# Will this change to a Trainium2 kernel pass its check?

The kernel runs 3 model parts in a row (aimv2, helium, llama1b) on the 8 cores of one Trainium2 chip. It is written with Tile and Bass and kept as a source tree under src/, which a build step joins into one file. The check builds it, runs it in the instruction-level simulator with the race detector on, and compares the outputs with a reference. The source before the change passes.

## The change

~~~diff
--- a/src/aimv2/stages.py
+++ b/src/aimv2/stages.py
@@ -5,12 +5,14 @@
 from src.common import norms, pe
 from src.helium import angles, fold
 from src.helium import loads as h_loads
+from src.llama1b import cache
 from src.llama1b import loads as l_loads
 def attention(K):
     with K.section("aimv2_attention") as (nc, A, L, W, R):
         nc.scalar.preload_act_table_set(norms.TABLES)
         loads.first(nc, A, W, K.ins, K.table)
         norms.constants(nc, A, L)
+        cache.constants(nc, A, L)
         loads.output(nc, A, W, K.ins, 0)
         K.pid = nc.sync.partition_id()
         loads.second(nc, A, W, K.ins, K.pid)
@@ -19,12 +21,13 @@
         h_loads.small(nc, A, W, K.ins)
         l_loads.small(nc, A, W, K.ins)
         loads.choice(nc, A, W, K.table, K.pid)
+        h_loads.raw("q", (0,))(nc, A, W, K.ins)
         front.run(nc, A, L, W, R)
     K.X.move(K.A["a_mixS"][:, :, :], K.A["a_mixT"][:, :], "mix", rearrange="R e (S t) -> S e R t", sizes=dict(R=8, S=8, t=64))
 def output(K):
+    K.resume("mix", h_loads.raw("q", (1,)), h_loads.raw("k"), loads.fourth)
     with K.section("helium_twice") as (nc, A, L, W, R):
         angles.twice(nc, A, L, W)
-    K.resume("mix", h_loads.raw("q"), h_loads.raw("k"))
     K.warm(12)
     with K.section("aimv2_output") as (nc, A, L, W, R):
         n = projection.residual(nc, A, L, W, R)
@@ -38,7 +41,7 @@
         L.ends(A, pe="a_wo a_mixS a_sq ones consts", act="a_xrT a_x1 a_sq a_rs eps", dve="a_xrT a_x1 a_xg a_g a_rs")
     for c in range(3):
         K.X.move(K.A[f"a_hmT{c}"][:, :, :, :], K.A[f"a_hm{c}"][:, :, :], repeat="R p k t -> S p R k t")
-    K.resume("last", loads.fourth, h_loads.raw("v"), h_loads.output(0, 1))
+    K.resume("last", h_loads.raw("v"), h_loads.output(0, 1, 2))
     with K.section("helium_fold_q") as (nc, A, L, W, R):
         fold.gains(nc, A, L, W)
         fold.chunks(nc, A, L, W, "q", range(6))
@@ -71,13 +74,14 @@
         for name in names:
             at = closing.reduce(nc, A, L, R, name)
             if c < 2:
-                s = closing.squares(nc, A, L, name, at)
-        if c < 2:
-            closing.factor(nc, A, L, R, c, s)
-        L.ends(A, pe="consts")
+                closing.squares(nc, A, L, name, at)
+        L.ends(A, pe="consts", act=f"a_ysq{c}" if c < 2 else "")
     if c < 2:
         K.X.move(K.A[f"a_yT{c}"][:, :, :, :], K.A[f"a_y{c}"][:, :, :], repeat="R p k t -> S p R k t")
-        K.X.move(K.A[f"a_yrsA{c}"][:, :, :], K.A[f"a_yrs{c}"][:, :], repeat="R p t -> S p R t")
+def factor(K, c):
+    with K.section(f"aimv2_factor{c}") as (nc, A, L, W, R):
+        closing.factor(nc, A, L, R, c, 0)
+    K.X.move(K.A[f"a_yrsA{c}"][:, :, :], K.A[f"a_yrs{c}"][:, :], repeat="R p t -> S p R t")
 def rows(K):
     K.X.settle("parts")
     for c in range(3):
--- a/src/helium/loads.py
+++ b/src/helium/loads.py
@@ -2,10 +2,10 @@
     W.load("h_g2", ins["helium_g_a"][:].rearrange("(c p k) -> p c k", c=2, k=8))
     for c, name in enumerate(("helium_cos", "helium_sin")):
         W.load("h_cs", ins[name][:, :].rearrange("(p i) e -> p i e", i=3), part=A["h_cs"][:, c, :, :], key=("h_cs", c))
-def raw(name):
+def raw(name, halves=(0, 1)):
     def load(nc, A, W, ins):
         parts = 2 if name == "q" else 1
-        for c in range(2):
+        for c in halves:
             for h in range(parts):
                 ks = slice(8 // parts * h, 8 // parts * (h + 1))
                 W.load("h_w" + name, ins["helium_w_" + name][c * 1024:(c + 1) * 1024, :].rearrange("(p k) m -> p k m", k=8)[:, ks, :],
--- a/src/helium/qkv.py
+++ b/src/helium/qkv.py
@@ -10,21 +10,26 @@
         out = A.f32(bank)[:, c * w:(c + 1) * w].rearrange("p (i r t) -> p r i t", r=8, t=16)
         last = pe.group(nc, out, ((A[name][:, k, at:at + 128], y[:, :, k, :].rearrange("p r (i t) -> p r i t", t=16)) for k in range(8)))
     return bank, L.pe.up(last)
-def run(nc, A, L, R, part):
+def first(nc, A, L, R, part):
+    cs = rope.tables(nc, A, L, R, part, rope.factors(nc, A, L, R, part))
+    bank, n = product(nc, A, L, R, part, 0)
+    L.dve.hold(nc.vector, cs)
+    d = rope.products(nc, A, L, part, bank, n, 0, 2)
+    R.free(bank, L.dve)
+    L.ends(A, pe="h_fq h_fk", dve=f"h_csT h_csr{part}")
+    return d
+def second(nc, A, L, R, part, d=0):
     w = 128 * (1 + part)
-    (kq, n0), (qv, n1) = (product(nc, A, L, R, part, first) for first in (0, 2))
-    L.dve.hold(nc.vector, rope.tables(nc, A, L, part, rope.factors(nc, A, L, R, part)))
-    d0 = rope.products(nc, A, L, part, kq, n0, 0, 2)
-    R.free(kq, L.dve)
-    d1 = rope.products(nc, A, L, part, qv, n1, 2, 3)
+    bank, n = product(nc, A, L, R, part, 2)
+    rope.sums(nc, A, L, R, part, 0, 2, d)
+    d = rope.products(nc, A, L, part, bank, n, 2, 3)
     v = A[f"h_vb{part}"][:, :]
-    n = L.dve.up(nc.vector.tensor_tensor(out=v, in0=A.f32(qv)[:, w:2 * w], in1=A[f"h_rs{part}"][:, :], op=ALU.mult))
-    R.free(qv, L.dve)
-    for a, b, at in ((0, 2, d0), (2, 3, d1)):
-        rope.sums(nc, A, L, R, part, a, b, at)
+    n = L.dve.up(nc.vector.tensor_tensor(out=v, in0=A.f32(bank)[:, w:2 * w], in1=A[f"h_rs{part}"][:, :], op=ALU.mult))
+    R.free(bank, L.dve)
+    rope.sums(nc, A, L, R, part, 2, 3, d)
     L.dve.hold(nc.tensor, n)
     evac.turned(nc, A, L, R, "act", [v[:, i * 128:(i + 1) * 128] for i in range(1 + part)], consts.get(A, "ident"),
                 128, 128, A["h_v"][:, part:2 * part + 1, :], "p (i e) -> p i e", e=128)
-    L.ends(A, pe=f"a_yT{part} h_fq h_fk h_fv h_qc{part} h_vb{part} consts", act="h_qr h_v",
-           dve=f"h_csT h_rs{part} h_csr{part} h_qc{part} h_vb{part}")
+    L.ends(A, pe=f"a_yT{part} h_fq h_fv h_qc{part} h_vb{part} consts", act="h_qr h_v",
+           dve=f"h_rs{part} h_csr{part} h_qc{part} h_vb{part}")
 
--- a/src/helium/rope.py
+++ b/src/helium/rope.py
@@ -1,20 +1,24 @@
 from concourse import mybir
 from src.common import consts, evac, pe
 ALU = mybir.AluOpType
-def factors(nc, A, L, R, part):
+def factors(nc, A, L, R, part, owners=slice(0, 8)):
     w, bank = 128 * (1 + part), R.take(nc.tensor)
-    out = A.f32(bank)[:, 0:w]
-    n = L.pe.up(nc.tensor.matmul(out.rearrange("p (i r t) -> p r i t", r=8, t=16), A["row1"][:, :],
-                                 A[f"a_yrsA{part}"][:, :, :].rearrange("p r (i t) -> p r i t", t=16), start=True, stop=True))
+    view = A.f32(bank)[:, 0:w].rearrange("p (i r t) -> p r i t", r=8, t=16)
+    row = A[f"a_yrsA{part}"][:, :, :].rearrange("p r (i t) -> p r i t", t=16)
+    n = L.pe.up(nc.tensor.matmul(view[:, owners, :, :], A["row1"][:, :], row[:, owners, :, :], start=True, stop=True))
     L.pe.last(A[f"a_yrsA{part}"], A["row1"])
-    return evac.leave(nc, A, L, R, "dve", bank, n, A[f"h_rs{part}"][:, :], out)[1]
-def tables(nc, A, L, part, at, some=None):
-    L.dve.hold(nc.vector, at)
-    first, here = 128 * part, some or slice(0, 128 * (1 + part))
-    rs, w = A[f"h_rs{part}"][:, here], here.stop - here.start
-    return L.dve.up(nc.vector.tensor_tensor(
+    return bank, n
+def tables(nc, A, L, R, part, factors, here=None):
+    bank, n = factors
+    first, here = 128 * part, here or slice(0, 128 * (1 + part))
+    rs, w = A.f32(bank)[:, here], here.stop - here.start
+    L.pe.hold(nc.vector, n)
+    n = L.dve.up(nc.vector.tensor_tensor(
         out=A[f"h_csr{part}"][:, :, here], in0=A["h_csT"][:, :, first + here.start:first + here.stop],
         in1=rs.unsqueeze(1).to_broadcast((128, 2, w)), op=ALU.mult))
+    L.dve.up(nc.vector.tensor_copy(out=A[f"h_rs{part}"][:, here], in_=rs))
+    R.free(bank, L.dve)
+    return n
 def products(nc, A, L, part, bank, at, a, b):
     w = 128 * (1 + part)
     L.pe.hold(nc.vector, at)
--- a/src/helium/scout.py
+++ b/src/helium/scout.py
@@ -4,15 +4,18 @@
 ALU = mybir.AluOpType
 def project(nc, A, L, R):
     y, banks = A["a_yT0"], [R.take(nc.tensor) for _ in range(2)]
-    for bank, name, at, first, step in ((0, "h_fk", 0, 0, 1), (0, "h_fq", 0, 32, 2), (0, "h_fq", 128, 48, 2), (1, "h_fv", 0, 0, 1)):
+    def some(bank, name, at, first, step):
         out = A.f32(banks[bank])[:, first:first + 32 // step].rearrange("p (r t) -> p r t", r=2)
-        last = pe.group(nc, out, ((A[name][:, k, at:at + 128], y[:, 0:2, k, step - 1::step]) for k in range(8)))
-        if at or bank:
-            L.pe.up(last)
+        return pe.group(nc, out, ((A[name][:, k, at:at + 128], y[:, 0:2, k, step - 1::step]) for k in range(8)))
+    some(0, "h_fk", 0, 0, 1)
+    some(0, "h_fq", 0, 32, 2)
+    n = L.pe.up(some(0, "h_fq", 128, 48, 2))
+    rs = rope.factors(nc, A, L, R, 0, slice(0, 2))
+    v = L.pe.up(some(1, "h_fv", 0, 0, 1))
     L.ends(A, pe="a_yT0 h_fq h_fk h_fv")
-    return banks, (L.pe.n - 1, L.pe.n)
-def rotate(nc, A, L, R, banks, at):
-    n = rope.tables(nc, A, L, 0, rope.factors(nc, A, L, R, 0), slice(0, 32))
+    return banks, (n, v), rs
+def rotate(nc, A, L, R, banks, at, rs):
+    n = rope.tables(nc, A, L, R, 0, rs, slice(0, 32))
     L.pe.hold(nc.vector, at[0])
     L.dve.hold(nc.vector, n)
     x, cs = A.f32(banks[0]), A["h_csr0"]
@@ -52,8 +55,12 @@
     lane.hold(nc.tensor, n)
     evac.product(nc, A, L, R, "dve", [(A["s_v"][:, :], A["s_pT"][:, :])], 128, 32, A["h_scout"][:, :, :].rearrange("p h t -> p (h t)"))
     L.dve.last(A["h_scout"])
+def touch(nc, A, L):
+    for name in ("h_csr0", "h_rs0", "s_qc", "s_qr", "s_vb", "s_p", "s_pT", "s_stat"):
+        t = A[name]
+        L.dve.up(nc.vector.memset(t[:, 0:1, 0:1] if len(t.shape) == 3 else t[:, 0:1], 0.0))
+        L.dve.last(t)
 def run(nc, A, L, R):
-    banks, at = project(nc, A, L, R)
-    attend(nc, A, L, R, *rotate(nc, A, L, R, banks, at))
+    attend(nc, A, L, R, *rotate(nc, A, L, R, *project(nc, A, L, R)))
     L.ends(A, pe="s_qc s_qr s_vb s_v s_p s_pT consts", act="s_v s_p s_stat", dve="s_qc s_qr s_vb s_p s_pT s_stat h_csr0 h_csT h_rs0")
 
--- a/src/helium/stages.py
+++ b/src/helium/stages.py
@@ -8,7 +8,17 @@
     K.X.move(K.A["h_scoutA"][:, :, :, :], K.A["h_scout"][:, :, :], repeat="R p h t -> S p R h t")
 def project(K, p):
     with K.section(f"helium_qkv{p}") as (nc, A, L, W, R):
-        qkv.run(nc, A, L, R, p)
+        qkv.second(nc, A, L, R, p, qkv.first(nc, A, L, R, p))
+def project_first(K):
+    with K.section("helium_kq1") as (nc, A, L, W, R):
+        qkv.first(nc, A, L, R, 1)
+        L.ends(A, pe="a_yT1", dve="h_rs1 h_qc1")
+def project_second(K):
+    with K.section("helium_qv1") as (nc, A, L, W, R):
+        qkv.second(nc, A, L, R, 1)
+def touch(K):
+    with K.section("helium_touch") as (nc, A, L, W, R):
+        scouting.touch(nc, A, L)
 def scores(K, i):
     with K.section(f"helium_scores{i}") as (nc, A, L, W, R):
         attention.exponents(nc, A, L, R, i, attention.scores(nc, A, L, R, i))
--- a/src/llama1b/stages.py
+++ b/src/llama1b/stages.py
@@ -4,9 +4,6 @@
 from src.llama1b import project as projections
 from src.llama1b import rope
 from src.llama1b import scores as scoring
-def constants(K):
-    with K.section("llama1b_constants") as (nc, A, L, W, R):
-        cache.constants(nc, A, L)
 def pairs(K, which, halves=(0, 1)):
     with K.section("llama1b_pairs") as (nc, A, L, W, R):
         for c in halves:
--- a/src/schedule.py
+++ b/src/schedule.py
@@ -12,40 +12,42 @@
                 a_plan.RECEIVED + h_plan.RECEIVED + l_plan.RECEIVED)
     with K.exchanges():
         aimv2.attention(K)
-        llama.constants(K)
         aimv2.output(K)
         aimv2.up(K, 0, ((("q", (6,)),), (("q", (7,)),), (("k", (0, 1)),)))
         aimv2.down(K, "0", (("k", (2, 3)),))
-        K.resume("parts", h_loads.output(2, 3), l_loads.weights("k", "v"))
-        aimv2.up(K, 1, ((("k", (4, 5)),), (("k", (6, 7)),), (("v", (0, 1)),)))
+        K.resume("parts", h_loads.output(3), l_loads.weights("k", "v"))
+        aimv2.up(K, 1, ((("k", (4, 5, 6)),), (("k", (7,)), ("v", (0, 1))), (("v", (2, 3, 4)),)))
         aimv2.close(K, 0)
-        aimv2.down(K, "10", (("v", (2, 3)),))
-        aimv2.down(K, "11", (("v", (4, 5, 6, 7)),))
+        aimv2.down(K, "10")
+        aimv2.factor(K, 0)
+        aimv2.down(K, "11", (("v", (5, 6, 7)),))
+        helium.touch(K)
         K.resume("parts", l_loads.weights("q"))
+        aimv2.up(K, 2, ((), (), ()))
         helium.scout(K)
         aimv2.close(K, 1)
+        aimv2.down(K, "2")
+        aimv2.factor(K, 1)
         llama.tables(K)
-        aimv2.up(K, 2, ((), (), ()))
         helium.residual(K, (0,))
         helium.answer(K)
         K.resume("last", l_loads.cache("K"), l_loads.cache("V"), l_loads.output)
-        aimv2.down(K, "2")
         helium.project(K, 0)
-        llama.gain(K)
         helium.scores(K, 0)
         helium.divide(K, 0)
-        llama.pairs(K, "K")
         helium.turn_weights(K, 0)
         helium.mix(K, 0)
+        helium.project_first(K)
+        llama.gain(K)
         helium.send(K, 0)
         llama.project(K)
-        helium.project(K, 1)
+        helium.project_second(K)
+        llama.pairs(K, "K")
         llama.keys(K, range(0, 8))
-        aimv2.close(K, 2)
         llama.place(K)
+        llama.scores(K)
         for i in (1, 2):
             helium.scores(K, i)
-        llama.scores(K)
         helium.divide(K, 1)
         helium.turn_weights(K, 1)
         llama.exponents(K)
@@ -60,6 +62,7 @@
         helium.mix(K, 2)
         helium.send(K, 2)
         llama.mix(K)
+        aimv2.close(K, 2)
         helium.residual(K, (1, 2))
         llama.output(K)
         helium.output(K, 0)
~~~

## Review

The diff rewrites project and rotate in src/helium/scout.py, moves the call of rope.factors, which takes a third PSUM bank, from rotate to project, and adds touch, which writes column 0 of eight tiles early. In the source before the change, which waits order the PSUM reads of rotate, and when are the banks freed?

~~~text
$ cat -n src/helium/scout.py | sed -n '1,60p'
1	from concourse import mybir
2	from src.common import consts, evac, pe, softmax
3	from src.helium import rope
4	ALU = mybir.AluOpType
5	def project(nc, A, L, R):
6	    y, banks = A["a_yT0"], [R.take(nc.tensor) for _ in range(2)]
7	    for bank, name, at, first, step in ((0, "h_fk", 0, 0, 1), (0, "h_fq", 0, 32, 2), (0, "h_fq", 128, 48, 2), (1, "h_fv", 0, 0, 1)):
8	        out = A.f32(banks[bank])[:, first:first + 32 // step].rearrange("p (r t) -> p r t", r=2)
9	        last = pe.group(nc, out, ((A[name][:, k, at:at + 128], y[:, 0:2, k, step - 1::step]) for k in range(8)))
10	        if at or bank:
11	            L.pe.up(last)
12	    L.ends(A, pe="a_yT0 h_fq h_fk h_fv")
13	    return banks, (L.pe.n - 1, L.pe.n)
14	def rotate(nc, A, L, R, banks, at):
15	    n = rope.tables(nc, A, L, 0, rope.factors(nc, A, L, R, 0), slice(0, 32))
16	    L.pe.hold(nc.vector, at[0])
17	    L.dve.hold(nc.vector, n)
18	    x, cs = A.f32(banks[0]), A["h_csr0"]
19	    L.dve.up(nc.vector.tensor_tensor(out=A["s_qc"][:, :, 0:32], in0=x[:, 0:32].unsqueeze(1).to_broadcast((128, 2, 32)),
20	                                     in1=cs[:, :, 0:32], op=ALU.mult))
21	    n = L.dve.up(nc.vector.tensor_tensor(
22	        out=A["s_qc"][:, :, 32:64].rearrange("p c (h t) -> p c h t", h=2),
23	        in0=x[:, 32:64].rearrange("p (h t) -> p h t", h=2).unsqueeze(1).to_broadcast((128, 2, 2, 16)),
24	        in1=cs[:, :, 1:32:2].unsqueeze(2).to_broadcast((128, 2, 2, 16)), op=ALU.mult))
25	    R.free(banks[0], L.dve)
26	    L.pe.hold(nc.vector, at[1])
27	    v = L.dve.up(nc.vector.tensor_tensor(out=A["s_vb"][:, :], in0=A.f32(banks[1])[:, 0:32], in1=A["h_rs0"][:, 0:32], op=ALU.mult))
28	    R.free(banks[1], L.dve)
29	    bank = R.take(nc.tensor)
30	    out = A.f32(bank)[:, 0:64]
31	    L.dve.hold(nc.tensor, n)
32	    n = L.pe.up(pe.group(nc, out, ((consts.get(A, m), A["s_qc"][:, c, :]) for c, m in enumerate(("ident", "swap")))))
33	    L.dve.hold(nc.tensor, v)
34	    v = evac.turned(nc, A, L, R, "act", [A["s_vb"][:, :]], consts.get(A, "ident"), 32, 128, A["s_v"][:, :])
35	    return evac.leave(nc, A, L, R, "dve", bank, n, A["s_qr"][:, :], out), v
36	def attend(nc, A, L, R, at, v):
37	    st, p, ident = A["s_stat"], A["s_p"], consts.get(A, "ident", 32)[:, 0:32]
38	    at[0].hold(nc.tensor, at[1])
39	    bank = R.take(nc.tensor)
40	    s = A.f32(bank)[0:32, 0:32]
41	    n = L.pe.up(pe.group(nc, s, ((A["s_qr"][:, 32:64], A["s_qr"][:, 0:32]), (ident, consts.get(A, "scout", 32)))))
42	    L.pe.hold(nc.vector, n)
43	    m = softmax.peak(nc, L, s, st[:, 0:1])
44	    L.dve.last(A.banks[bank])
45	    n = softmax.exponents(nc, L, s, p[:, :], st[:, 0:1], st[:, 1:2], m)
46	    R.free(bank, L.act)
47	    L.act.hold(nc.vector, n)
48	    softmax.inverse(nc, L, st[:, 1:2], st[:, 2:3])
49	    L.dve.hold(nc.tensor, softmax.weigh(nc, L, p[:, :], st[:, 2:3]))
50	    lane, n = evac.turned(nc, A, L, R, "dve", [p[:, :]], ident, 32, 32, A["s_pT"][:, :])
51	    v[0].hold(nc.tensor, v[1])
52	    lane.hold(nc.tensor, n)
53	    evac.product(nc, A, L, R, "dve", [(A["s_v"][:, :], A["s_pT"][:, :])], 128, 32, A["h_scout"][:, :, :].rearrange("p h t -> p (h t)"))
54	    L.dve.last(A["h_scout"])
55	def run(nc, A, L, R):
56	    banks, at = project(nc, A, L, R)
57	    attend(nc, A, L, R, *rotate(nc, A, L, R, banks, at))
58	    L.ends(A, pe="s_qc s_qr s_vb s_v s_p s_pT consts", act="s_v s_p s_stat", dve="s_qc s_qr s_vb s_p s_pT s_stat h_csr0 h_csT h_rs0")
~~~

The lines showed that rotate holds at[0] and at[1] before it reads banks 0 and 1 and frees both on dve, and that run ends the scout tiles per lane; touch now calls L.dve.last on eight of those tiles before any reader. The helpers L.up, hold, last and ends, and R.take and R.free, come from src/common; what do lanes.py's own lines do with counts and last accesses?

~~~text
$ cat -n src/common/lanes.py | sed -n '1,80p'
1	from contextlib import contextmanager
2	class Lane:
3	    def __init__(self, home, name):
4	        self.home, self.sem, self.n, self.seen = home, home.tc.alloc_semaphore(name), 0, {}
5	    def up(self, ins, by=1):
6	        ins.then_inc(self.sem, by)
7	        self.n += by
8	        return self.n
9	    def hold(self, engine, n):
10	        if n > self.seen.get(engine.engine, 0):
11	            engine.wait_ge(self.sem, n)
12	            self.seen[engine.engine] = n
13	    def last(self, *tensors):
14	        self.home.done.setdefault((self.sem, self.n), []).extend(t[:] for t in tensors)
15	class Lanes:
16	    def __init__(self, tc, loads):
17	        self.tc, self.done = tc, None
18	        self.pe, self.act, self.dve, self.pool = (Lane(self, n) for n in ("pe", "act", "dve", "pool"))
19	        self.loads = [Lane(self, f"load{i}") for i in range(loads)]
20	    def engine(self, nc, on):
21	        return (nc.vector, self.dve) if on == "dve" else (nc.scalar, self.act)
22	    def ends(self, A, **names):
23	        for lane, text in names.items():
24	            if text:
25	                getattr(self, lane).last(*(A[name] for name in text.split()))
26	    @contextmanager
27	    def section(self, name):
28	        lanes = [self.pe, self.act, self.dve, self.pool, *self.loads]
29	        for lane in lanes:
30	            lane.n, lane.seen = 0, {}
31	        self.done = {}
32	        with self.tc.tile_critical(name=name, done=self.done):
33	            yield
34	            for lane in lanes:
35	                if lane.n:
36	                    self.done.setdefault((lane.sem, lane.n), [])
37	        self.done = None
~~~

The lines showed that counts restart per section, hold waits for the count given unless the engine has held as much already, and last files tiles under the lane's current count. In the diff tables returns the count of h_csr and copies h_rs one count later, while line 27 of scout.py reads h_rs0 on nc.vector; do the docs say whether two instructions of one engine need a semaphore between write and read?

~~~text
$ grep -rnE '[Ss]ame[- ]engine|same queue|in[- ]order|pipelin|race detect|own engine|drain' docs
(library or docs, not printed)
~~~

The grep pointed to docs/trainium-docs/engines/02-vector-engine.md, lines 325 to 354: the drain that follows each DVE op is no protection for a DVE read of what the op just before it wrote (measured on trn2, relaxed ordering, no semaphore), and, in a model that the page says no vendor document describes, a held instruction waits at its start for all earlier Vector instructions to finish. The pair at stake is the h_rs0 tensor_copy in tables and the s_vb multiply in rotate; is that pair reported?

~~~text
$ cat -n docs/trainium-docs/engines/02-vector-engine.md | sed -n '311,360p'
(library or docs, not printed)
~~~

Line 325 showed, for stale reads measured on trn2 between consecutive DVE operations with no semaphore under the default relaxed ordering, that a semaphore, one DVE operation in between or strict ordering removes them, and that in raw Bass the semaphore is the kernel's to write; the lines read do not say whether the detector reports such a pair. That decides the h_rs0 copy against line 27 of scout.py; where in lib does the race detector set its rule for two accesses of one engine?

~~~text
$ grep -rnE '[Rr]ace.?[Dd]etect.*(engine|order|same)|same.engine.*(race|order|RAW|hazard|read)|(class|def) .*[Rr]ace' lib/concourse
(library or docs, not printed)
~~~

The grep pointed to lib/concourse/race_detector.pyi, classes at lines 41 to 54 and RaceDetector at 112, but showed no rule. Open hazards: h_rs0 read at scout.py line 27 past a hold for one count less, the same in qkv.second, a third PSUM bank in the scout, touch before readers, reordered K.resume. Does the stub state how two accesses of one engine are ordered?

~~~text
$ cat -n lib/concourse/race_detector.pyi | sed -n '1,80p'
(library or docs, not printed)
~~~

The stub lines named the report classes and showed no rule on two DVE accesses to an SBUF tile. The pair still open is the tensor_copy into h_rs0 in tables and its DVE reader in rotate, with two DVE multiplies between and no wait on the copy's count; which docs lines speak of read-after-write on one engine or of program order?

~~~text
$ grep -rnE '([Rr]ead.after.write|RAW\b|program order|back-to-back).{0,250}|[Rr]ace.{0,80}(same engine|one engine|own engine|each engine)' docs
(library or docs, not printed)
~~~

The grep pointed to docs/trainium-docs/programming-models/01-bass.md, line 204, item 5 of its list of semaphore rules, and to 02-vector-engine.md line 325 already read. Do the items before line 204 name same-engine SBUF pairs on the Vector engine and the detector?

~~~text
$ cat -n docs/trainium-docs/programming-models/01-bass.md | sed -n '180,225p'
(library or docs, not printed)
~~~

The lines showed in item 4 that same-engine waits are often required, without naming the detector. The diff's qkv.second also reads h_rs on nc.vector after tables copied it; the hunk of rope.py stops at products, and rope.sums is called between. In the source before the change, does products or sums make nc.vector wait for a dve count that covers the copy?

~~~text
$ cat -n src/helium/rope.py | sed -n '1,60p'
1	from concourse import mybir
2	from src.common import consts, evac, pe
3	ALU = mybir.AluOpType
4	def factors(nc, A, L, R, part):
5	    w, bank = 128 * (1 + part), R.take(nc.tensor)
6	    out = A.f32(bank)[:, 0:w]
7	    n = L.pe.up(nc.tensor.matmul(out.rearrange("p (i r t) -> p r i t", r=8, t=16), A["row1"][:, :],
8	                                 A[f"a_yrsA{part}"][:, :, :].rearrange("p r (i t) -> p r i t", t=16), start=True, stop=True))
9	    L.pe.last(A[f"a_yrsA{part}"], A["row1"])
10	    return evac.leave(nc, A, L, R, "dve", bank, n, A[f"h_rs{part}"][:, :], out)[1]
11	def tables(nc, A, L, part, at, some=None):
12	    L.dve.hold(nc.vector, at)
13	    first, here = 128 * part, some or slice(0, 128 * (1 + part))
14	    rs, w = A[f"h_rs{part}"][:, here], here.stop - here.start
15	    return L.dve.up(nc.vector.tensor_tensor(
16	        out=A[f"h_csr{part}"][:, :, here], in0=A["h_csT"][:, :, first + here.start:first + here.stop],
17	        in1=rs.unsqueeze(1).to_broadcast((128, 2, w)), op=ALU.mult))
18	def products(nc, A, L, part, bank, at, a, b):
19	    w = 128 * (1 + part)
20	    L.pe.hold(nc.vector, at)
21	    x = A.f32(bank)[:, 0:(b - a) * w].rearrange("p (h t) -> p h t", h=b - a)
22	    return L.dve.up(nc.vector.tensor_tensor(
23	        out=A[f"h_qc{part}"][:, :, a:b, :], in0=x.unsqueeze(1).to_broadcast((128, 2, b - a, w)),
24	        in1=A[f"h_csr{part}"][:, :, :].unsqueeze(2).to_broadcast((128, 2, b - a, w)), op=ALU.mult))
25	def sums(nc, A, L, R, part, a, b, at):
26	    w, bank = 128 * (1 + part), R.take(nc.tensor)
27	    L.dve.hold(nc.tensor, at)
28	    out = A.f32(bank)[:, 0:(b - a) * w].rearrange("p (h t) -> p h t", h=b - a)
29	    x = A[f"h_qc{part}"]
30	    n = L.pe.up(pe.group(nc, out, ((consts.get(A, m), x[:, c, a:b, :]) for c, m in enumerate(("ident", "swap")))))
31	    return evac.leave(nc, A, L, R, "act", bank, n, A["h_qr"][:, a:b, 128 * part:128 * part + w], out)
~~~

The lines showed that sums makes nc.tensor, not nc.vector, hold a dve count, and products makes nc.vector hold a pe count; neither waits on nc.vector for the copy of h_rs. In old factors plus tables the hold at line 12 covered h_rs before any reader. What does lib say about accesses of a same engine, which decides whether the missing wait is reported?

~~~text
$ grep -rnE '[Ss]ame[- ]engine|program order|its own (earlier|previous)|(race|detector).{0,60}(in order|pipelin|earlier instruction)' lib/concourse
(library or docs, not printed)
~~~

The lib lines stated no detector rule for compute accesses of one engine, so that question stays open there. The passing source is the other evidence: where does src/ make the vector or scalar engine wait on its own lane?

~~~text
$ grep -rnE 'dve\.hold\(nc\.vector|act\.hold\(nc\.scalar|hold\(engine|lane\.hold' src
src/aimv2/norm.py:12:    L.act.hold(nc.scalar, norms.square_sum(nc, L, A["a_x"][:, i, :], A["a_junk"][:, :], ss))
src/aimv2/output.py:25:    L.dve.hold(nc.vector, n)
src/aimv2/output.py:41:        L.dve.hold(nc.vector, L.dve.n)
src/aimv2/attend.py:5:        lane.hold(nc.tensor, n)
src/aimv2/attend.py:27:    lane.hold(nc.tensor, n)
src/common/stream.py:13:            lane.hold(engine, lane.n)
src/common/stream.py:16:            before.hold(engine, n)
src/common/stream.py:27:                lane.hold(engine, n)
src/common/evac.py:11:    L.pe.hold(engine, at)
src/common/ring.py:13:            lane.hold(engine, n)
src/common/softmax.py:11:    L.dve.hold(nc.vector, L.dve.up(nc.vector.reciprocal(out=out, in_=total)))
src/common/norms.py:18:    L.act.hold(nc.scalar, a)
src/llama1b/mix.py:18:        L.pe.hold(engine, n)
src/llama1b/rope.py:19:    L.dve.hold(nc.vector, n)
src/llama1b/scores.py:19:    L.dve.hold(nc.vector, L.dve.n)
src/llama1b/scores.py:28:    L.dve.hold(nc.vector, L.dve.up(nc.vector.tensor_tensor(out=st[:, 5:6], in0=st[:, 3:4], in1=st[:, 4:5], op=ALU.add)))
src/helium/rope.py:12:    L.dve.hold(nc.vector, at)
src/helium/scout.py:17:    L.dve.hold(nc.vector, n)
src/helium/scout.py:52:    lane.hold(nc.tensor, n)
src/helium/fold.py:9:    L.dve.hold(nc.vector, n)
src/helium/fold.py:18:        L.dve.hold(nc.vector, first[k])
src/helium/qkv.py:16:    L.dve.hold(nc.vector, rope.tables(nc, A, L, part, rope.factors(nc, A, L, R, part)))
~~~

The list showed own-lane waits, among them softmax.py line 11; in rotate and in qkv.py it showed scout.py line 17 and qkv.py line 16, and in the diff both hold the count of h_csr, not that of the copy. The ring at src/common/ring.py line 13, reached through R.take, holds too: does it make the vector engine wait for a dve count?

~~~text
$ cat -n src/common/ring.py | sed -n '1,40p'
1	class Ring:
2	    def __init__(self, A, banks):
3	        self.A, self.banks, self.at, self.credit, self.kept = A, banks, 0, {}, set()
4	    def open(self):
5	        self.credit = {}
6	    def take(self, engine):
7	        while self.banks[self.at % len(self.banks)] in self.kept:
8	            self.at += 1
9	        bank = self.banks[self.at % len(self.banks)]
10	        self.at += 1
11	        if bank in self.credit:
12	            lane, n = self.credit.pop(bank)
13	            lane.hold(engine, n)
14	        return bank
15	    def keep(self, bank):
16	        self.kept.add(bank)
17	        return bank
18	    def free(self, bank, lane):
19	        self.kept.discard(bank)
20	        self.credit[bank] = (lane, lane.n)
21	        lane.last(self.A.banks[bank])
~~~

The ring lines showed that take makes the engine passed to it wait for the credit of that bank, and the scout and rope lines pass nc.tensor; free adds no wait on nc.vector. The bank count was not shown. So nothing read orders the h_rs0 copy with its DVE reader; does the check report that pair, or does it let two DVE instructions of one queue pass?

## Verdict

1. The change makes rope.tables multiply h_csT by the PSUM factors, take that count n, copy the factors into h_rs at count n+1, and return n.
2. Before, factors evacuated h_rs first; rope.py line 12 made nc.vector hold that count, so every later DVE read of h_rs in that section was covered.
3. Now scout.rotate holds n on nc.vector (line 17 of the old file), which covers h_csr0 and not the copy. Line 27 then reads h_rs0[:, 0:32] on nc.vector. Between them stand two multiplies and L.pe.hold for at[1]; project issues that matmul group before the copy, so it does not order the copy.
4. In qkv.second for part 0 the v multiply reads h_rs0 likewise: the hold of cs is n, products waits on pe, and sums holds dve on nc.tensor after the product group it would need to precede. Part 1 is split into two sections.
5. lanes.py lines 9-12 wait for the count given, unless the engine has held as much already; ring.py line 13 holds on nc.tensor here. 01-bass.md says that same-engine waits are often required; 02-vector-engine.md says, of stale reads measured on trn2 between consecutive DVE operations with no semaphore under the default relaxed ordering, that a semaphore, one DVE operation in between or strict ordering removes them. The detector's rule was not found.
6. The scout took a third PSUM bank through rope.factors before the change too. The moved loads, the touch tiles and the new section order stay open. The unwaited h_rs0 read weighs most and likely is reported.

Forecast: data race.

## The check

~~~text
tile_stack_aimv2_helium_llama1b.py: 47 modules, 1518 lines
E   concourse.bass_interp.WorkerRaceCondition: Worker process crashed during simulation: 2 (exit code 1), 7 (exit code 1)
E   Worker 2 raised bass_rust.RaceCondition: Single-core race (core 1)
E   READ(timed_kernel/h_rs0_164) without proper synchronization with prior op WRITE(timed_kernel/h_rs0_164) which is DVE instruction #109, but this READ is only synchronized with DVE instructions through #108.
E   Prior Instruction I-1419 : DVE TensorCopy out=[dt.float32@timed_kernel/h_rs0_164_set:[[128, 128], [1, 32]]] in=[dt.float32@bank2_set:[[512, 128], [1, 32]]]  update:S[dve]++1 layer=timed_kernel
E   Current Instruction I-1424 : DVE TensorTensor wait:S[act]>=44 out=[dt.bfloat16@timed_kernel/s_vb_168_set:[[32, 128], [1, 32]]] in=[dt.float32@bank1_set:[[512, 128], [1, 32]], dt.float32@timed_kernel/h_rs0_164_set:[[128, 128], [1, 32]]] op=AluOpType.mult  update:S[dve]++1 layer=timed_kernel
E   Prior WRITE AP: PhysicalAccessPattern(ap=[[128, 128], [1, 32]], offset=0, dtype=dt.float32, dynamic_ap_info=None, memref='timed_kernel/h_rs0_164', memsetref='timed_kernel/h_rs0_164_set', shape_register=None, bass_ap=None)
E   Current READ AP: PhysicalAccessPattern(ap=[[128, 128], [1, 32]], offset=0, dtype=dt.float32, dynamic_ap_info=None, memref='timed_kernel/h_rs0_164', memsetref='timed_kernel/h_rs0_164_set', shape_register=None, bass_ap=None)
E   Shadow view of prior WRITE:794
E   Shadow view of current READ:794
E   Prior Instruction Traceback:
E     File "test_sim_stack_aimv2_helium_llama1b.py", line 1161, in test_tile_stack_aimv2_helium_llama1b
E       _rtest()
E     File "test_sim_stack_aimv2_helium_llama1b.py", line 867, in test_tile_stack_aimv2_helium_llama1b
E       _ret = tile_stack_aimv2_helium_llama1b_kernel(tc, ins, outs)
E     File "src/main.py:14, in tile_stack_aimv2_helium_llama1b_kernel
E       schedule__run(tc, ins, outs)
E     File "src/schedule.py:27, in schedule__run
E       helium_stages__scout(K)
E     File "src/helium/stages.py:7, in helium_stages__scout
E       helium_scout__run(nc, A, L, R)
E     File "src/helium/scout.py:64, in helium_scout__run
E       helium_scout__attend(nc, A, L, R, *helium_scout__rotate(nc, A, L, R, *helium_scout__project(nc, A, L, R)))
E     File "src/helium/scout.py:18, in helium_scout__rotate
E       n = helium_rope__tables(nc, A, L, R, 0, rs, slice(0, 32))
E     File "src/helium/rope.py:19, in helium_rope__tables
E       L.dve.up(nc.vector.tensor_copy(out=A[f"h_rs{part}"][:, here], in_=rs))
E   Current Instruction Traceback:
E     File "test_sim_stack_aimv2_helium_llama1b.py", line 1161, in test_tile_stack_aimv2_helium_llama1b
E       _rtest()
E     File "test_sim_stack_aimv2_helium_llama1b.py", line 867, in test_tile_stack_aimv2_helium_llama1b
E       _ret = tile_stack_aimv2_helium_llama1b_kernel(tc, ins, outs)
E     File "src/main.py:14, in tile_stack_aimv2_helium_llama1b_kernel
E       schedule__run(tc, ins, outs)
E     File "src/schedule.py:27, in schedule__run
E       helium_stages__scout(K)
E     File "src/helium/stages.py:7, in helium_stages__scout
E       helium_scout__run(nc, A, L, R)
E     File "src/helium/scout.py:64, in helium_scout__run
E       helium_scout__attend(nc, A, L, R, *helium_scout__rotate(nc, A, L, R, *helium_scout__project(nc, A, L, R)))
E     File "src/helium/scout.py:30, in helium_scout__rotate
E       v = L.dve.up(nc.vector.tensor_tensor(out=A["s_vb"][:, :], in0=A.f32(banks[1])[:, 0:32], in1=A["h_rs0"][:, 0:32], op=helium_scout__ALU.mult))
E   caused by RuntimeError: in instruction I-1424: OpDebugInfo(OpDebugInfoData { op_name: None, tensorizer_id: None, filename: Some("tile_stack_aimv2_helium_llama1b.py"), lineno: Some(1095), bass_funcname: Some("helium_scout__rotate"), kernel_name: Some("test_tile_stack_aimv2_helium_llama1b:timed_kernel"), 
E   (The other workers' errors are in this exception's `raised`, and on stderr.)
1 failed
~~~

## Finding the cause

The check reported the pair: it names h_rs0, DVE instruction 109 as the copy at rope.py line 19, and a read at scout.py line 30 synchronized through 108. The message leads to the changed rotate; which lines there stand between tables and the s_vb multiply, and which name still carries the copy's count when s_vb is reached?

~~~text
$ cat -n src/helium/scout.py | sed -n '1,40p'
1	from concourse import mybir
2	from src.common import consts, evac, pe, softmax
3	from src.helium import rope
4	ALU = mybir.AluOpType
5	def project(nc, A, L, R):
6	    y, banks = A["a_yT0"], [R.take(nc.tensor) for _ in range(2)]
7	    def some(bank, name, at, first, step):
8	        out = A.f32(banks[bank])[:, first:first + 32 // step].rearrange("p (r t) -> p r t", r=2)
9	        return pe.group(nc, out, ((A[name][:, k, at:at + 128], y[:, 0:2, k, step - 1::step]) for k in range(8)))
10	    some(0, "h_fk", 0, 0, 1)
11	    some(0, "h_fq", 0, 32, 2)
12	    n = L.pe.up(some(0, "h_fq", 128, 48, 2))
13	    rs = rope.factors(nc, A, L, R, 0, slice(0, 2))
14	    v = L.pe.up(some(1, "h_fv", 0, 0, 1))
15	    L.ends(A, pe="a_yT0 h_fq h_fk h_fv")
16	    return banks, (n, v), rs
17	def rotate(nc, A, L, R, banks, at, rs):
18	    n = rope.tables(nc, A, L, R, 0, rs, slice(0, 32))
19	    L.pe.hold(nc.vector, at[0])
20	    L.dve.hold(nc.vector, n)
21	    x, cs = A.f32(banks[0]), A["h_csr0"]
22	    L.dve.up(nc.vector.tensor_tensor(out=A["s_qc"][:, :, 0:32], in0=x[:, 0:32].unsqueeze(1).to_broadcast((128, 2, 32)),
23	                                     in1=cs[:, :, 0:32], op=ALU.mult))
24	    n = L.dve.up(nc.vector.tensor_tensor(
25	        out=A["s_qc"][:, :, 32:64].rearrange("p c (h t) -> p c h t", h=2),
26	        in0=x[:, 32:64].rearrange("p (h t) -> p h t", h=2).unsqueeze(1).to_broadcast((128, 2, 2, 16)),
27	        in1=cs[:, :, 1:32:2].unsqueeze(2).to_broadcast((128, 2, 2, 16)), op=ALU.mult))
28	    R.free(banks[0], L.dve)
29	    L.pe.hold(nc.vector, at[1])
30	    v = L.dve.up(nc.vector.tensor_tensor(out=A["s_vb"][:, :], in0=A.f32(banks[1])[:, 0:32], in1=A["h_rs0"][:, 0:32], op=ALU.mult))
31	    R.free(banks[1], L.dve)
32	    bank = R.take(nc.tensor)
33	    out = A.f32(bank)[:, 0:64]
34	    L.dve.hold(nc.tensor, n)
35	    n = L.pe.up(pe.group(nc, out, ((consts.get(A, m), A["s_qc"][:, c, :]) for c, m in enumerate(("ident", "swap")))))
36	    L.dve.hold(nc.tensor, v)
37	    v = evac.turned(nc, A, L, R, "act", [A["s_vb"][:, :]], consts.get(A, "ident"), 32, 128, A["s_v"][:, :])
38	    return evac.leave(nc, A, L, R, "dve", bank, n, A["s_qr"][:, :], out), v
39	def attend(nc, A, L, R, at, v):
40	    st, p, ident = A["s_stat"], A["s_p"], consts.get(A, "ident", 32)[:, 0:32]
~~~

The diff's qkv.second reads h_rs after the same tables call in the project of part 0, so the same pair can stand there; in src/helium/qkv.py as changed, which waits on nc.vector come between first's copy and second's v multiply, and what count does d carry?

~~~text
$ cat -n src/helium/qkv.py | sed -n '1,40p'
1	from concourse import mybir
2	from src.common import consts, evac, pe
3	from src.helium import rope
4	ALU = mybir.AluOpType
5	HEADS = (("h_fk", 0), ("h_fq", 0), ("h_fq", 128), ("h_fv", 0))
6	def product(nc, A, L, R, part, first):
7	    w, y, bank = 128 * (1 + part), A[f"a_yT{part}"], R.take(nc.tensor)
8	    for c in range(2):
9	        name, at = HEADS[first + c]
10	        out = A.f32(bank)[:, c * w:(c + 1) * w].rearrange("p (i r t) -> p r i t", r=8, t=16)
11	        last = pe.group(nc, out, ((A[name][:, k, at:at + 128], y[:, :, k, :].rearrange("p r (i t) -> p r i t", t=16)) for k in range(8)))
12	    return bank, L.pe.up(last)
13	def first(nc, A, L, R, part):
14	    cs = rope.tables(nc, A, L, R, part, rope.factors(nc, A, L, R, part))
15	    bank, n = product(nc, A, L, R, part, 0)
16	    L.dve.hold(nc.vector, cs)
17	    d = rope.products(nc, A, L, part, bank, n, 0, 2)
18	    R.free(bank, L.dve)
19	    L.ends(A, pe="h_fq h_fk", dve=f"h_csT h_csr{part}")
20	    return d
21	def second(nc, A, L, R, part, d=0):
22	    w = 128 * (1 + part)
23	    bank, n = product(nc, A, L, R, part, 2)
24	    rope.sums(nc, A, L, R, part, 0, 2, d)
25	    d = rope.products(nc, A, L, part, bank, n, 2, 3)
26	    v = A[f"h_vb{part}"][:, :]
27	    n = L.dve.up(nc.vector.tensor_tensor(out=v, in0=A.f32(bank)[:, w:2 * w], in1=A[f"h_rs{part}"][:, :], op=ALU.mult))
28	    R.free(bank, L.dve)
29	    rope.sums(nc, A, L, R, part, 2, 3, d)
30	    L.dve.hold(nc.tensor, n)
31	    evac.turned(nc, A, L, R, "act", [v[:, i * 128:(i + 1) * 128] for i in range(1 + part)], consts.get(A, "ident"),
32	                128, 128, A["h_v"][:, part:2 * part + 1, :], "p (i e) -> p i e", e=128)
33	    L.ends(A, pe=f"a_yT{part} h_fq h_fv h_qc{part} h_vb{part} consts", act="h_qr h_v",
34	           dve=f"h_rs{part} h_csr{part} h_qc{part} h_vb{part}")
~~~

The lines answered: in rotate line 24 gives the name n the count of the second multiply, which comes after the copy, and no name keeps the copy's, and in second the name d carries the count of first's products, which comes after the copy, but nc.vector does not hold it. The patch adds one own-lane hold before each reader of h_rs0; does the check then pass, or what does it report next?

The message names h_rs0: DVE instruction 109, the tensor_copy at rope.py line 19, writes columns 0 to 31, and the s_vb multiply at scout.py line 30 reads them while synchronized with DVE through 108. The change made tables multiply h_csT by the factors in PSUM, return that multiply's count, and copy the factors into h_rs one count later. Scout.py line 20 holds the returned count on nc.vector, and line 29 waits for a pe count whose matmul group does not wait for the copy. Before, tables held the evacuation of h_rs first, so both readers were covered. In qkv.py, line 27 reads h_rs0 for part 0 in the same section as its copy; lines 16 and 25 also leave nc.vector without a hold of the copy, so it likely races too.

~~~diff
--- a/src/helium/qkv.py
+++ b/src/helium/qkv.py
@@ -22,6 +22,7 @@
     w = 128 * (1 + part)
     bank, n = product(nc, A, L, R, part, 2)
     rope.sums(nc, A, L, R, part, 0, 2, d)
+    L.dve.hold(nc.vector, d)
     d = rope.products(nc, A, L, part, bank, n, 2, 3)
     v = A[f"h_vb{part}"][:, :]
     n = L.dve.up(nc.vector.tensor_tensor(out=v, in0=A.f32(bank)[:, w:2 * w], in1=A[f"h_rs{part}"][:, :], op=ALU.mult))
--- a/src/helium/scout.py
+++ b/src/helium/scout.py
@@ -16,6 +16,7 @@
     return banks, (n, v), rs
 def rotate(nc, A, L, R, banks, at, rs):
     n = rope.tables(nc, A, L, R, 0, rs, slice(0, 32))
+    copied = L.dve.n
     L.pe.hold(nc.vector, at[0])
     L.dve.hold(nc.vector, n)
     x, cs = A.f32(banks[0]), A["h_csr0"]
@@ -27,6 +28,7 @@
         in1=cs[:, :, 1:32:2].unsqueeze(2).to_broadcast((128, 2, 2, 16)), op=ALU.mult))
     R.free(banks[0], L.dve)
     L.pe.hold(nc.vector, at[1])
+    L.dve.hold(nc.vector, copied)
     v = L.dve.up(nc.vector.tensor_tensor(out=A["s_vb"][:, :], in0=A.f32(banks[1])[:, 0:32], in1=A["h_rs0"][:, 0:32], op=ALU.mult))
     R.free(banks[1], L.dve)
     bank = R.take(nc.tensor)
~~~

The race on h_rs0 in rotate should be gone, and the v multiply of part 0 should be ordered after its copy as well. The check likely passes; a later report on the moved loads or the split sections stays possible, since those lines were not all read.

~~~text
tile_stack_aimv2_helium_llama1b.py: 47 modules, 1521 lines
Relative error of output 0 in the simulator: 3.955e-03
Relative error of output 1 in the simulator: 6.254e-03
Relative error of output 2 in the simulator: 7.598e-03
1 passed
~~~

The fix was run again with one part left out at a time (lines of the changed kernel):
- src/helium/qkv.py:25: needed; without it: E   concourse.bass_interp.WorkerRaceCondition: Worker process crashed during simulation: 1 (exit code 1), 3 (exit code 1), 4 (exit code 1), 5 (exit code 1), 8 (exit code 1)
- src/helium/scout.py:19: needed; without it: E   NameError: name 'copied' is not defined
- src/helium/scout.py:30: needed; without it: E   concourse.bass_interp.WorkerRaceCondition: Worker process crashed during simulation: 8 (exit code 1)

## Why

In the changed src/helium/rope.py, tables returns the count of the h_csr multiply and copies the factors into h_rs one count later. In src/helium/scout.py, rotate held the returned count on nc.vector, then read h_rs0 for s_vb. The check raised RaceCondition on h_rs0: the copy was DVE instruction 109, the read synchronized through 108. In src/helium/qkv.py, second read h_rs0 for part 0 with no nc.vector hold covering the copy. With a hold before each reader the check passed. Leaving out either hold gave WorkerRaceCondition again; those two lines name no tile, so h_rs0 in qkv.py rests on the source.

In these runs, reads of h_rs0 on nc.vector passed where that engine had first waited for a dve count at or past the write; without such a wait the check failed.

Read before the verdict: src/helium/scout.py:1-60, src/common/lanes.py:1-80, docs/trainium-docs/engines/02-vector-engine.md:311-360, lib/concourse/race_detector.pyi:1-80, docs/trainium-docs/programming-models/01-bass.md:180-225, src/helium/rope.py:1-60, src/common/ring.py:1-40.
